# Will this change to a Trainium2 kernel pass its check?

The kernel runs 3 model parts in a row (internlm, longf, tinymoe) on the 8 cores of one Trainium2 chip. It is written with Tile and Bass and kept as a source tree under src/, which a build step joins into one file. The check builds it, runs it in the instruction-level simulator with the race detector on, and compares the outputs with a reference. The source before the change passes.

## The change

~~~diff
--- a/src/common/memory.py
+++ b/src/common/memory.py
@@ -3,6 +3,8 @@
 WEIGHTS2 = CONSTANTS_END
 X_OWN = WEIGHTS2 + 23_040
 Y_ALL = X_OWN + 2560
+FIRST = Y_ALL + 8192
+OWN_ROWS = FIRST + 4096
 BIASES = Y_ALL + 5 * 4096
 WORK = BIASES + 1792
 WORK_END = END
--- a/src/common/stream.py
+++ b/src/common/stream.py
@@ -8,7 +8,7 @@
     src: Any
     queue: str = "sync"
 class Stream:
-    def __init__(self, tc, marks, ring=12, soft=3):
+    def __init__(self, tc, marks, ring=12, soft=6):
         self.tc, self.nc, self.marks, self.count = tc, tc.nc, marks, 0
         self.hard = cycle([tc.alloc_semaphore(f"stream_{n}") for n in range(ring)])
         self.soft = cycle([tc.alloc_semaphore(f"soft_{n}") for n in range(soft)])
--- a/src/internlm/attention.py
+++ b/src/internlm/attention.py
@@ -4,6 +4,7 @@
 from src.common.types import BF16, F32, P
 from src.internlm.config import HEAD, QUERIES, SCALE, TILES
 BANK_TILES = 4
+LATER = (0, TILES - 1)
 def score(k, plan, i, g):
     ring = k.pairs if i < BANK_TILES else k.wide
     out = ring.take("score", [P, i + 1, P], F32)
@@ -13,30 +14,32 @@
         k.nc.tensor.matmul(out[:, first:last, :], lhsT=query, rhs=keys[:, first:last, :], start=True, stop=last <= i)
     chain(k.nc, out[:, i, :], [(k.consts.ident[:], k.consts.upto[:])], start=False)
     return out
+def score_heads(k, plan, i):
+    plan.scores[i] = [score(k, plan, i, g)[:].rearrange("t j r -> t (j r)") for g in range(QUERIES)]
 def begin_weights(k, plan, i):
-    scores = [score(k, plan, i, g)[:].rearrange("t j r -> t (j r)") for g in range(QUERIES)]
     tiles = plan.weighted[i] = [plan.weights.take() for _ in range(QUERIES)]
     flat = [t[:].rearrange("t j r -> t (j r)")[:, : (i + 1) * P] for t in tiles]
     plan.scored[i] = flat, plan.small.take()[:]
-    exponents(k.nc, flat, scores, SCALE, plan.scored[i][1])
+    exponents(k.nc, flat, plan.scores[i], SCALE, plan.scored[i][1])
 def end_weights(k, plan, i):
     normalize(k.nc, *plan.scored[i])
 def weigh(k, plan, i):
+    score_heads(k, plan, i)
     begin_weights(k, plan, i)
     end_weights(k, plan, i)
-def flip_weights(k, plan, i):
+def flip_weights(k, plan, i, engines=("dve", "act")):
     count = i + 1
     turned = plan.weightsT.take()
-    turns = k.pairs if count == TILES else k.turns
-    for g, engine in enumerate(("dve", "act")):
-        bank = turns.take("turn", [P, count, P], BF16)
+    for g, engine in enumerate(engines):
+        bank = (k.flips if i in LATER else k.turns).take("turn", [P, count, P], BF16)
         flip(k.nc, bank, [plan.weighted[i][g][:, j, :] for j in range(count)], k.consts.ident)
         copy(k.nc, engine, turned[:, :count, g, :], bank[:])
     plan.weighted[i] = turned
-def mix_values(k, link, plan, i):
-    out = (k.sums if i == TILES - 1 else k.mixes).take("mix", [HEAD, QUERIES, P], F32)
+def mix_values(k, plan, i):
+    out = (k.sums if i in LATER else k.mixes).take("mix", [HEAD, QUERIES, P], F32)
     chain(k.nc, out[:], [(plan.v[:, j, :], plan.weighted[i][:, j]) for j in range(i + 1)])
-    mix = plan.mix.take()
-    copy(k.nc, "act", mix[:], out[:])
-    link.gather(plan.mix_all[i][:], mix[:], "R e g t -> S e R g t")
+    plan.mixed[i] = plan.mix.take()
+    copy(k.nc, "act", plan.mixed[i][:], out[:])
+def gather_heads(link, plan, i):
+    link.gather(plan.mix_all[i][:], plan.mixed[i][:], "R e g t -> S e R g t")
 
--- a/src/internlm/loads.py
+++ b/src/internlm/loads.py
@@ -2,10 +2,10 @@
 from src.common.types import P
 from src.internlm.config import ANGLE_PARTS, CHUNKS, QUERIES, STEPS, TILES, WEIGHTS
 from src.internlm.tokens import far_columns, near_columns
-def projection_loads(k, plan, c):
+def projection_loads(k, plan, c, weights):
     size = STEPS // CHUNKS
-    for (name, _), tile in zip(WEIGHTS, plan.w[c]):
-        src = k.ins[f"internlm_{name}"][:, :].rearrange("(p s) n -> p s n", s=STEPS)
+    for w in weights:
+        tile, src = plan.w[c][w], k.ins[f"internlm_{WEIGHTS[w][0]}"][:, :].rearrange("(p s) n -> p s n", s=STEPS)
         yield Load(tile, tile[:], src[:, c * size : (c + 1) * size, :])
 def angle_loads(k, plan, part):
     rows = slice(ANGLE_PARTS[part][0] * P, (ANGLE_PARTS[part][-1] + 1) * P)
@@ -15,11 +15,13 @@
     x = [Load(plan.x[i], plan.x[i][:], k.ins["internlm_x"][i * P : (i + 1) * P, :]) for i in range(TILES)]
     yield Load(plan.gain_row, plan.gain_row[:], k.ins["internlm_g_a"][:].unsqueeze(0), "scalar")
     yield x[0]
-    yield from projection_loads(k, plan, 0)
+    yield from projection_loads(k, plan, 0, (1, 2))
     yield x[1]
+    yield from projection_loads(k, plan, 1, (1, 2))
     yield from angle_loads(k, plan, 0)
-    yield from projection_loads(k, plan, 1)
     yield x[2]
+    yield from projection_loads(k, plan, 0, (0,))
+    yield from projection_loads(k, plan, 1, (0,))
     yield from angle_loads(k, plan, 1)
     yield from x[3:]
 def output_loads(k, plan, core):
--- a/src/internlm/output.py
+++ b/src/internlm/output.py
@@ -13,7 +13,7 @@
 def own_first(plan):
     return plan.y_far[:, TILES * FAR_COLUMNS :]
 def project_near(k, link, plan, i):
-    out = project_columns(k, k.outputs, plan, i, plan.w_near, plan.x_near[:, i, :])
+    out = project_columns(k, k.outputs if i else k.lone, plan, i, plan.w_near, plan.x_near[:, i, :])
     if i == 0:
         copy(k.nc, "act", own_first(plan), out[:])
         return
@@ -21,7 +21,7 @@
     copy(k.nc, "dve", y[:], out[:])
     link.gather(plan.y_near[i][:], y[:], "R t c -> S t R c")
 def project_far(k, plan, i):
-    out = project_columns(k, k.far, plan, i, plan.w_far, plan.x_far[:, i, :])
+    out = project_columns(k, k.far if i else k.lone, plan, i, plan.w_far, plan.x_far[:, i, :])
     copy(k.nc, "act", own_far(plan, i), out[:])
 def send_far(link, plan):
     plan.landed = link.to_first([plan.far[:, :, :]], [(lambda rank: plan.far[rank, :, :], plan.y_far[:])])
--- a/src/internlm/plan.py
+++ b/src/internlm/plan.py
@@ -1,5 +1,5 @@
 from src.common.arena import A, B, C, D, Ring
-from src.common.memory import GATHERED, WORK, WORK_END, X_OWN, Y_ALL
+from src.common.memory import FIRST, GATHERED, WORK, WORK_END, X_OWN, Y_ALL
 from src.common.types import BF16, CORES, F32, P
 from src.internlm.config import ANGLE_PARTS, CHUNKS, FAR_COLUMNS, HEAD, NEAR_COLUMNS, PACK, QUERIES, STEPS, TILES, TURNED, WEIGHTS, WIDTH
 class Plan:
@@ -7,13 +7,13 @@
         a = k.arena
         tiles = range(TILES)
         self.x = [a.sbuf("x", [P, WIDTH], BF16, C + 4096 * i, "load-attn1") for i in tiles]
-        size, at, self.w = STEPS // CHUNKS, C + 20_480, []
-        for c in range(CHUNKS):
-            self.w.append([])
-            for name, width in WEIGHTS:
-                self.w[c].append(a.sbuf(name, [P, size, width], BF16, at, "load-attn1"))
-                at += size * width * 2
+        s, self.w = k.area(C + 20_480, C + 36_864), [[None] * len(WEIGHTS) for _ in range(CHUNKS)]
+        for w in (1, 2, 0):
+            for c in range(CHUNKS):
+                name, width = WEIGHTS[w]
+                self.w[c][w] = s.take(name, [P, STEPS // CHUNKS, width], BF16, "load-attn1" if w else "load-attn2")
         self.xT = Ring(a, "xT", [P, STEPS, P], BF16, D, 2, "attn1")
+        self.first_xT = a.sbuf("first_xT", [P, STEPS, P], BF16, FIRST, "attn1-attn2")
         self.mix_all = [a.sbuf("mix_all", [P, CORES, QUERIES, P], BF16, GATHERED + 4096 * i, "load-proj1") for i in tiles]
         s = k.area(D + 28_672, D + 36_864)
         self.w_near = s.take("w_near", [P, CORES, QUERIES, NEAR_COLUMNS], BF16, "load-proj1")
@@ -37,6 +37,7 @@
         ]
         self.root = s.take("root", [P, TILES], F32, "load-attn1")
         self.mean_square = s.take("mean_square", [P, TILES], F32, "load-attn1")
+        self.squares = s.take("squares", [P, 2], F32, "load-attn1")
         self.raw = s.ring("raw", [P, TURNED, HEAD], BF16, 1, "attn1")
         self.qk = s.ring("qk", [P, TURNED, HEAD], BF16, 1, "attn1")
         self.part = s.ring("part", [P, 2, TURNED, HEAD], BF16, 1, "attn1")
@@ -46,7 +47,8 @@
         self.weightsT = s.ring("weightsT", [P, TILES, QUERIES, P], BF16, 1, "attn1")
         self.small = s.ring("small", [P, 4, QUERIES], F32, 4, "attn1")
         self.mix = s.ring("mix", [P, QUERIES, P], BF16, 3, "attn1")
-        self.scaled, self.flipped, self.projected, self.heads, self.scored, self.weighted = {}, {}, {}, {}, {}, {}
+        self.scaled, self.flipped, self.projected, self.raws, self.heads = {}, {}, {}, {}, {}
+        self.scores, self.scored, self.weighted, self.mixed = {}, {}, {}, {}
     def angles_of(self, i):
         part = next(n for n, tiles in enumerate(ANGLE_PARTS) if i in tiles)
         return [t[:, i - ANGLE_PARTS[part][0], :] for t in self.angles[part]]
--- a/src/internlm/qkv.py
+++ b/src/internlm/qkv.py
@@ -1,37 +1,45 @@
 from src.common.evac import copy, scaled
 from src.common.pe import flip
 from src.common.types import ALU, BF16, F32, P
-from src.internlm.config import CHUNKS, HEAD, QKV, STEPS, TURNED
-def project(k, plan, i, steps):
-    if steps[0] == 0:
-        plan.projected[i] = k.heads.take("qkv", [P, QKV], F32)
-    out, xT, size = plan.projected[i], plan.flipped[i], STEPS // CHUNKS
-    for s in steps:
-        at = 0
-        for tile in plan.w[s // size]:
-            width = tile.shape[-1]
-            start, stop = (s, at) == (0, 0), s == STEPS - 1 and at + width == QKV
-            rhs = tile[:, s % size, :]
-            k.nc.tensor.matmul(out[:, at : at + width], lhsT=xT[:, s, :], rhs=rhs, start=start, stop=stop, skip_group_check=True)
-            at += width
-def turn_heads(k, plan, i):
-    nc = k.nc
-    root, qkv = plan.root[:, i : i + 1], plan.projected[i]
-    raw, part, qk = plan.raw.take(), plan.part.take(), plan.qk.take()
-    scaled(nc, "act", raw[:].rearrange("t h e -> t (h e)"), qkv[:, 0 : TURNED * HEAD], root)
-    scaled(nc, "act", plan.v[:, i, :], qkv[:, TURNED * HEAD :], root)
-    pairs, straight, crossed, out = (t.rearrange("t h (two e) -> t h two e", two=2) for t in (raw[:], part[:, 0], part[:, 1], qk[:]))
+from src.internlm.config import CHUNKS, HEAD, QKV, QUERIES, STEPS, TURNED, WEIGHTS
+QUERY, KEY = range(QUERIES), range(QUERIES, TURNED)
+SIZE = STEPS // CHUNKS
+def spot(weight):
+    at = sum(width for _, width in WEIGHTS[:weight])
+    return slice(at, at + WEIGHTS[weight][1])
+def open_bank(k, plan, i):
+    plan.projected[i] = k.heads.take("qkv", [P, QKV], F32)
+def project(k, plan, i, chunk, weights, start, stop):
+    out, xT = plan.projected[i], plan.flipped[i]
+    for n in range(SIZE):
+        for w in weights:
+            first, last = (n, w) == (0, weights[0]), (n, w) == (SIZE - 1, weights[-1])
+            rhs = plan.w[chunk][w][:, n, :]
+            lhsT = xT[:, chunk * SIZE + n, :]
+            k.nc.tensor.matmul(out[:, spot(w)], lhsT=lhsT, rhs=rhs, start=start and first, stop=stop and last, skip_group_check=True)
+def scale_heads(k, plan, i, heads=range(TURNED)):
+    some, root, qkv = slice(heads[0], heads[-1] + 1), plan.root[:, i : i + 1], plan.projected[i]
+    raw = plan.raws[i] = plan.raw.take()
+    wide = qkv[:, heads[0] * HEAD : (heads[-1] + 1) * HEAD]
+    scaled(k.nc, "act", raw[:, some].rearrange("t h e -> t (h e)"), wide, root)
+    if heads[-1] == KEY[0]:
+        scaled(k.nc, "act", plan.v[:, i, :], qkv[:, TURNED * HEAD :], root)
+def turn_heads(k, plan, i, heads=range(TURNED)):
+    nc, count, some = k.nc, len(heads), slice(heads[0], heads[-1] + 1)
+    raw, part, qk = plan.raws[i], plan.part.take(), plan.qk.take()
+    views = (raw[:, some], part[:, 0, some], part[:, 1, some], qk[:, some])
+    pairs, straight, crossed, out = (t.rearrange("t h (two e) -> t h two e", two=2) for t in views)
     cos, sin = plan.angles_of(i)
-    cos = cos.unsqueeze(1).unsqueeze(1).to_broadcast([P, TURNED, 2, HEAD // 2])
-    sin = sin.unsqueeze(1).to_broadcast([P, TURNED, HEAD // 2])
+    cos = cos.unsqueeze(1).unsqueeze(1).to_broadcast([P, count, 2, HEAD // 2])
+    sin = sin.unsqueeze(1).to_broadcast([P, count, HEAD // 2])
     nc.vector.tensor_tensor(straight, pairs, cos, ALU.mult)
     for half in range(2):
         nc.vector.tensor_tensor(crossed[:, :, half, :], pairs[:, :, 1 - half, :], sin, ALU.mult)
     for half, op in enumerate((ALU.subtract, ALU.add)):
         nc.vector.tensor_tensor(out[:, :, half, :], straight[:, :, half, :], crossed[:, :, half, :], op)
     plan.heads[i] = qk
-def flip_heads(k, plan, i):
-    bank = k.flips.take("flip", [P, TURNED, P], BF16)
-    flip(k.nc, bank, [plan.heads[i][:, h, :] for h in range(TURNED)], k.consts.ident)
-    copy(k.nc, "dve", plan.qkT[:, i], bank[:])
+def flip_heads(k, plan, i, heads=range(TURNED)):
+    bank = k.flips.take("flip", [P, len(heads), P], BF16)
+    flip(k.nc, bank, [plan.heads[i][:, h, :] for h in heads], k.consts.ident)
+    copy(k.nc, "dve", plan.qkT[:, i, heads[0] : heads[-1] + 1], bank[:])
 
--- a/src/internlm/tokens.py
+++ b/src/internlm/tokens.py
@@ -18,14 +18,21 @@
 def scale_tokens(k, plan, i):
     plan.scaled[i] = plan.xg.take()
     k.nc.vector.tensor_tensor(plan.scaled[i][:], plan.x[i][:], plan.gain[:], ALU.mult)
+def square_half(k, plan, i, half):
+    columns = slice(half * WIDTH // 2, (half + 1) * WIDTH // 2)
+    mean_square(k.nc, plan.squares[:, half : half + 1], plan.x[i][:, columns], WIDTH, plan.junk.take()[:, columns])
+def add_squares(k, plan, i, core):
+    k.nc.gpsimd.tensor_tensor(plan.mean_square[:, i : i + 1], plan.squares[:, 0:1], plan.squares[:, 1:2], ALU.add)
+    roots(k, plan, i, core)
 def statistics(k, plan, i, core):
-    one = slice(i, i + 1)
-    mean_square(k.nc, plan.mean_square[:, one], plan.x[i][:], WIDTH, plan.junk.take()[:])
-    inverse_root(k.nc, plan.root[:, one], plan.mean_square[:, one], EPS, k.consts.half[:])
+    mean_square(k.nc, plan.mean_square[:, i : i + 1], plan.x[i][:], WIDTH, plan.junk.take()[:])
+    roots(k, plan, i, core)
+def roots(k, plan, i, core):
+    inverse_root(k.nc, plan.root[:, i : i + 1], plan.mean_square[:, i : i + 1], EPS, k.consts.half[:])
     k.nc.gpsimd.tensor_copy(plan.x_near[:, i, :], plan.x[i][:, near_columns(core)])
     k.nc.gpsimd.tensor_copy(plan.x_far[:, i, :], plan.x[i][:, far_columns(core)])
 def flip_tokens(k, plan, i):
-    xT = plan.flipped[i] = plan.xT.take()
+    xT = plan.flipped[i] = plan.xT.take() if i else plan.first_xT
     blocks = plan.scaled[i][:].rearrange("t (p s) -> t s p", s=STEPS)
     for half, engine in enumerate(("dve", "act")):
         bank = k.flips.take("flip", [P, HALF, P], BF16)
--- a/src/longf/plan.py
+++ b/src/longf/plan.py
@@ -1,5 +1,5 @@
 from src.common.arena import D
-from src.common.memory import BIASES, EARLY, GATHERED, LATE, WEIGHTS2, WORK, WORK_END, X_OWN, Y_ALL
+from src.common.memory import BIASES, EARLY, GATHERED, LATE, OWN_ROWS, WEIGHTS2, WORK, WORK_END, X_OWN
 from src.common.types import BF16, CORES, F32, P
 from src.longf.config import HALF, HEADS, HIDDEN_STEPS, NEAR, NEAR_OWN, NEAR_TILES, OWN, QKV, ROWS, STEPS, TILES, TOKENS, WIDTH
 class Plan:
@@ -26,11 +26,11 @@
         s = k.area(WORK, WORK_END - 1760)
         self.mix = s.take("mix2", [P, TOKENS], BF16, "attn2-ffn2")
         self.mix_all = s.take("mix2_all", [P, CORES, OWN], BF16, "attn2-ffn2")
-        self.near_wide = s.ring("near_wide", [NEAR, WIDTH], BF16, 1, "crit2")
         self.scored, self.weighted, self.flipped = {}, {}, {}
     def _near(self, k):
         s = k.area(LATE, LATE + 24_576)
         self.xT = s.ring("x2T", [P, STEPS, P], BF16, 2, "attn2-crit2")
+        self.near_wide = s.ring("near_wide", [NEAR, WIDTH], BF16, 1, "crit2")
         self.near_mix = s.take("near_mix", [P, NEAR], BF16, "attn2-crit2")
         self.near_mix_all = s.take("near_mix_all", [P, CORES, NEAR], BF16, "attn2-crit2")
         self.near_mask = s.take("near_mask", [NEAR, NEAR_TILES * P], BF16, "attn2-crit2")
@@ -44,10 +44,10 @@
         s = k.area(D + 1536, D + 3520)
         self.norms = s.take("norms", [P, 2, HALF], BF16, "attn2-ffn2")
         self.params = s.take("params", [P, 2 * STEPS + 1, 8], F32, "attn2-ffn2")
-        s = k.area(WORK_END - 1760, WORK_END)
+        s = k.area(WORK_END - 1760, WORK_END - 160)
         self.scratch = s.ring("scratch2", [P, 24], F32, 2, "crit2-ffn2")
     def _own(self, k):
-        s = k.area(X_OWN, Y_ALL)
+        s = k.area(OWN_ROWS, OWN_ROWS + 2048)
         self.total = s.take("total2", [P, STEPS, OWN], BF16, "ffn2")
         self.midT = s.take("mid2T", [P, STEPS, OWN], BF16, "ffn2")
         s = k.area(WEIGHTS2, WEIGHTS2 + 4608)
--- a/src/schedule.py
+++ b/src/schedule.py
@@ -9,7 +9,6 @@
 from src.internlm import output as output1
 from src.internlm import qkv as qkv1
 from src.internlm import tokens as tokens1
-from src.internlm.config import STEPS as STEPS1
 from src.internlm.config import TILES as TILES1
 from src.internlm.plan import Plan as Plan1
 from src.longf import attention as attention2
@@ -25,8 +24,7 @@
 from src.tinymoe import tokens as tokens3
 from src.tinymoe.pipeline import Pipeline
 from src.tinymoe.plan import Plan as Plan3
-QUARTER = STEPS1 // 4
-LATER_SENDS = 13
+LATER_SENDS = 14
 class Schedule:
     def __init__(self, k):
         self.k = k
@@ -46,23 +44,43 @@
     def begin(self):
         self.load(loads1.first_loads(self.k, self.one))
         self.core, self.pool_core = self.k.nc.sync.partition_id(), self.k.nc.gpsimd.partition_id()
-        self.connect([t[:] for t in self.one.mix_all[:-1] + [self.one.y_near[i] for i in (1, 2, 3)]], 2 * TILES1 - 3, spare=LATER_SENDS)
+        self.connect([t[:] for t in self.one.mix_all[1:-1] + [self.one.y_near[i] for i in (1, 2, 3)]], 2 * TILES1 - 4, spare=LATER_SENDS)
     def internlm(self):
         k, p = self.k, self.one
+        def kv(i, c):
+            if c == 0:
+                qkv1.open_bank(k, p, i)
+            qkv1.project(k, p, i, c, (1, 2), c == 0, (i, c) == (0, 1))
+        def q(i, c):
+            if (i, c) == (0, 0):
+                qkv1.open_bank(k, p, i)
+            qkv1.project(k, p, i, c, (0,), (i, c) == (0, 0), c == 1)
         return {
             "load_w_o": lambda: self.load(loads1.output_loads(k, p, self.pool_core)),
             "stats": lambda i: tokens1.statistics(k, p, i, self.pool_core),
+            "square": lambda i, half: tokens1.square_half(k, p, i, half),
+            "add_squares": lambda i: tokens1.add_squares(k, p, i, self.pool_core),
             "flip": lambda i: tokens1.flip_tokens(k, p, i),
             "spread_gain": lambda: tokens1.spread_gain(k, p),
             "scale": lambda i: tokens1.scale_tokens(k, p, i),
-            "project": lambda i, q: qkv1.project(k, p, i, range(q * QUARTER, (q + 1) * QUARTER)),
+            "kv": kv,
+            "q": q,
+            "raise_heads": lambda i: qkv1.scale_heads(k, p, i),
+            "raise_key": lambda: qkv1.scale_heads(k, p, 0, qkv1.KEY),
+            "raise_query": lambda: qkv1.scale_heads(k, p, 0, qkv1.QUERY),
             "turn": lambda i: qkv1.turn_heads(k, p, i),
+            "turn_key": lambda: qkv1.turn_heads(k, p, 0, qkv1.KEY),
+            "turn_query": lambda: qkv1.turn_heads(k, p, 0, qkv1.QUERY),
+            "flip_key": lambda: qkv1.flip_heads(k, p, 0, qkv1.KEY),
+            "flip_query": lambda: qkv1.flip_heads(k, p, 0, qkv1.QUERY),
             "flip_heads": lambda i: qkv1.flip_heads(k, p, i),
             "weigh": lambda i: attention1.weigh(k, p, i),
             "begin_weights": lambda i: attention1.begin_weights(k, p, i),
             "end_weights": lambda i: attention1.end_weights(k, p, i),
-            "flip_weights": lambda i: attention1.flip_weights(k, p, i),
-            "mix": lambda i: attention1.mix_values(k, self.link, p, i),
+            "flip_weights": lambda i, *engines: attention1.flip_weights(k, p, i, engines or ("dve", "act")),
+            "score": lambda i: attention1.score_heads(k, p, i),
+            "mix": lambda i: (attention1.mix_values(k, p, i), i and attention1.gather_heads(self.link, p, i)),
+            "send_first": lambda: attention1.gather_heads(self.link, p, 0),
             "near_out": lambda i: output1.project_near(k, self.link, p, i),
             "far_out": lambda i: output1.project_far(k, p, i),
             "send_far": lambda: output1.send_far(self.link, p),
@@ -72,8 +90,8 @@
     def longf(self):
         k, p = self.k, self.two
         def near_links():
-            arrivals = (p.near_mix_all, p.near_parts, p.near_out_rows, self.one.mix_all[-1], self.one.y_near[4])
-            self.connect([t[:] for t in arrivals], 5, "near")
+            arrivals = (p.near_mix_all, p.near_parts, p.near_out_rows, self.one.mix_all[-1], self.one.y_near[4], self.one.mix_all[0])
+            self.connect([t[:] for t in arrivals], 6, "near")
         def last_links():
             arrivals = (p.mix_all, p.midT_all, *p.parts, self.three.parts, self.three.y_all)
             self.connect([*(t[:] for t in arrivals), self.one.far[:, :, :]], 8, "last")
--- a/src/score.py
+++ b/src/score.py
@@ -10,8 +10,20 @@
 spread_gain = step("spread_gain")
 scale = step("scale")
 load_w_o = step("load_w_o")
-project = step("project")
+kv = step("kv")
+q = step("q")
+raise_heads = step("raise_heads")
+raise_key = step("raise_key")
+raise_query = step("raise_query")
 turn = step("turn")
+turn_key = step("turn_key")
+turn_query = step("turn_query")
+flip_key = step("flip_key")
+flip_query = step("flip_query")
+score = step("score")
+square = step("square")
+add_squares = step("add_squares")
+send_first = step("send_first")
 flip_heads = step("flip_heads")
 weigh = step("weigh")
 flip_weights = step("flip_weights")
@@ -63,14 +75,13 @@
 load_lower = step("load_lower")
 INTERNLM = (
     spread_gain(), wake(20), scale(0), flip(0), stats(0), load_biases(), load_rows(),
-    project(0, 0), project(0, 1), scale(1), flip(1), stats(1), scale(2), project(0, 2), project(0, 3), turn(0), load_w_o(), stats(2),
-    load_heads(), project(1, 0), project(1, 1), flip(2), project(1, 2), scale(3), flip_heads(0), weigh(0), project(1, 3),
-    turn(1), stats(3),
-    project(2, 0), project(2, 1), flip_heads(1), flip_weights(0), flip(3), weigh(1), mix(0), project(2, 2), scale(4),
-    project(2, 3), turn(2), stats(4), late_consts(),
-    project(3, 0), flip_heads(2), flip_weights(1), project(3, 1), mix(1), weigh(2), flip(4), project(3, 2), project(3, 3),
-    turn(3), flip_weights(2), project(4, 0), flip_heads(3), mix(2), weigh(3), project(4, 1), project(4, 2), project(4, 3),
-    flip_weights(3), turn(4), mix(3), near_out(1), flip_heads(4), begin_weights(4), near_out(2), end_weights(4), near_out(3),
+    kv(0, 0), scale(1), flip(1), stats(1), kv(0, 1), raise_key(), turn_key(), scale(2), load_w_o(), load_heads(),
+    kv(1, 0), kv(1, 1), flip_key(), flip(2), stats(2), q(1, 0), q(1, 1), scale(3), raise_heads(1), turn(1), kv(2, 0),
+    flip(3), stats(3), kv(2, 1), flip_heads(1), q(2, 0), score(1), begin_weights(1), q(2, 1), raise_heads(2), end_weights(1), turn(2),
+    kv(3, 0), late_consts(), kv(3, 1), flip_weights(1), scale(4), q(3, 0), flip_heads(2), mix(1), q(3, 1), raise_heads(3),
+    score(2), begin_weights(2), turn(3), square(4, 0), flip(4), flip_heads(3), end_weights(2), score(3), flip_weights(2, "act", "act"),
+    begin_weights(3), kv(4, 0), mix(2), kv(4, 1), end_weights(3), flip_weights(3), square(4, 1), add_squares(4), q(4, 0), mix(3), q(4, 1),
+    raise_heads(4), turn(4), near_out(1), flip_heads(4), score(4), begin_weights(4), near_out(2), end_weights(4), near_out(3),
 )
 CROSSING = (
     links(0), near_consts(), flip2(0), project2(0), flip2(1), flip_heads2(0), project2(1), flip2(2), mark(1),
@@ -78,19 +89,19 @@
 )
 LONGF = (
     near_attend(0), mix(4), near_attend(1), near(0), warm(2), near_attend(2), near_attend(3),
-    flip_rows(), weigh2(0), mark(2), load_small(), load_lift(0, 1, after=2), load_lift(1, after=2), near_out(4),
+    flip_rows(), weigh2(0), mark(2), load_small(), load_lift(0, 1, after=2), load_lift(1, after=2), q(0, 0), q(0, 1), raise_query(), turn_query(),
+    near_out(4),
     near(1), far_out(3), near(2), far_out(2), near(3), near(4), near(5), near(6), mark_sent(4), load_lower(0, after=4),
-    weigh2(1), merge_gains(), far_out(4),
-    near(7), far_out(0), near(8), mark_sent(3), flip2(3), project2(3), load_lift(2, after=3), flip_heads2(3), near_out(0),
-    load_own(),
+    flip_query(), score(0), merge_gains(), begin_weights(0), far_out(4), end_weights(0), flip_weights(0), mix(0),
+    near(7), near(8), send_first(), mark_sent(3), flip2(3), project2(3), load_lift(2, after=3), flip_heads2(3), weigh2(1), load_own(),
 )
 TINYMOE = (
     flip3(), keep3(), far_out(1), links(1), weigh2(2), lift(0, 0), flip_weights2(0), lift(0, 1), mix2(0), flip_weights2(1), weigh2(3),
     lift(0, 2), mix2(1), flip_weights2(2), lift(0, 3), mix2(2), flip_weights2(3), lift(1, 0), mix2(3), own(0), load_lower(1), load_lift(3),
-    load_lower(2), scales(), send_far(), lift(1, 1), lift(1, 2), factors(), gate(0), lift(1, 3), gate(1),
+    load_lower(2), scales(), lift(1, 1), lift(1, 2), factors(), gate(0), lift(1, 3), gate(1),
     spread_norm(0), spread_norm(1), lower(0), lift(2, 0), lift(2, 1), own(1), lift(2, 2), lift(2, 3), own(2), mark_sent(6),
-    load_lower(3, after=6), load_lift(4), load_lower(4), gate(2), lower(1), expert(3), own_lift(0), own_lift(1), own_lift(2),
-    lower(3), own_lower(0), own_lower(1), own_lower(2), own(3), own_lower(3), own_lower(4), own_lower(5), own(4),
+    load_lower(3, after=6), load_lift(4), load_lower(4), gate(2), lower(1), expert(3), far_out(0), near_out(0), send_far(), own_lift(0), own_lift(1),
+    own_lift(2), lower(3), own_lower(0), own_lower(1), own_lower(2), own(3), own_lower(3), own_lower(4), own_lower(5), own(4),
     store_near(1, 2, 3, 4), store_far(), lift(4), gate(4), own(5), lower(4), finish(0), own(6), own(7), finish(1), finish(2),
 )
 
--- a/src/tinymoe/plan.py
+++ b/src/tinymoe/plan.py
@@ -33,10 +33,11 @@
         self.yT = d.take("yT", [P, source, TOKENS], BF16, "moe-moe2")
         self.squares = d.take("squares", [P, source, TOKENS], BF16, "moe")
         self.hidden = k.area(D, D + 1536).ring("hidden3", [P, HIDDEN_STEPS, TOKENS], BF16, 2, "moe-moe2")
+        s = k.area(WORK_END - 160, WORK_END)
         self.gain_raw = s.take("gain3", [P, STEPS // 2, 2], BF16, "attn2-moe2")
         self.merged = s.take("merged", [P, 2, STEPS], F32, "attn2-moe2")
         self.gates = s.take("gates", [TOKENS, EXPERTS], BF16, "attn2-moe2")
-        s = k.area(GATHERED, GATHERED + 10_240)
+        s = k.area(GATHERED + 4096, GATHERED + 12_288)
         self.parts = s.take("parts3", [TOKENS, CORES, COLUMNS], BF16, "ffn2-out")
         self.y_all = s.take("y3_all", [TOKENS, CORES, COLUMNS], BF16, "ffn2-out")
         self.total = s.take("total3", [TOKENS, COLUMNS], BF16, "ffn2-out")
~~~

## Review

The diff places FIRST and OWN_ROWS inside the Y_ALL range and moves near_wide, gain_raw and parts3 to new offsets, and adds first_xT. Which tiles and areas in src/ are placed by those region names?

~~~text
$ grep -rnE 'GATHERED|WORK_END|X_OWN|Y_ALL|WEIGHTS2|BIASES|\bEARLY\b|\bLATE\b|CONSTANTS_END|\bFIRST\b|OWN_ROWS' src
src/tinymoe/plan.py:2:from src.common.memory import GATHERED, WORK, WORK_END
src/tinymoe/plan.py:21:        s = k.area(WORK + 2048, WORK_END - 1760)
src/tinymoe/plan.py:28:        d = k.area(D + 3520, GATHERED)
src/tinymoe/plan.py:39:        s = k.area(GATHERED, GATHERED + 10_240)
src/internlm/plan.py:2:from src.common.memory import GATHERED, WORK, WORK_END, X_OWN, Y_ALL
src/internlm/plan.py:17:        self.mix_all = [a.sbuf("mix_all", [P, CORES, QUERIES, P], BF16, GATHERED + 4096 * i, "load-proj1") for i in tiles]
src/internlm/plan.py:22:        s = k.area(X_OWN, Y_ALL)
src/internlm/plan.py:26:            i: a.sbuf("y_near", [P, CORES, NEAR_COLUMNS], BF16, Y_ALL + 1536 * (i - 1), "load-attn2") for i in tiles if i
src/internlm/plan.py:28:        self.y_far = a.sbuf("y_far", [P, PACK], BF16, Y_ALL + 6144, "load-attn2")
src/internlm/plan.py:34:        s = k.area(WORK, WORK_END)
src/common/memory.py:2:from src.common.program import CONSTANTS_END
src/common/memory.py:3:WEIGHTS2 = CONSTANTS_END
src/common/memory.py:4:X_OWN = WEIGHTS2 + 23_040
src/common/memory.py:5:Y_ALL = X_OWN + 2560
src/common/memory.py:6:BIASES = Y_ALL + 5 * 4096
src/common/memory.py:7:WORK = BIASES + 1792
src/common/memory.py:8:WORK_END = END
src/common/memory.py:9:EARLY = C
src/common/memory.py:10:LATE = C + 12_288
src/common/memory.py:11:GATHERED = D + 8192
src/common/program.py:5:CONSTANTS_END = SMALL + 1088
src/common/program.py:10:        self.consts = Consts(self.nc, Area(self.arena, SMALL, CONSTANTS_END))
src/common/program.py:28:    def area(self, start=CONSTANTS_END, end=END):
src/longf/plan.py:2:from src.common.memory import BIASES, EARLY, GATHERED, LATE, WEIGHTS2, WORK, WORK_END, X_OWN, Y_ALL
src/longf/plan.py:8:        s = k.area(WEIGHTS2, X_OWN)
src/longf/plan.py:13:        s = k.area(BIASES, WORK)
src/longf/plan.py:20:        s = k.area(EARLY, LATE)
src/longf/plan.py:26:        s = k.area(WORK, WORK_END - 1760)
src/longf/plan.py:32:        s = k.area(LATE, LATE + 24_576)
src/longf/plan.py:47:        s = k.area(WORK_END - 1760, WORK_END)
src/longf/plan.py:50:        s = k.area(X_OWN, Y_ALL)
src/longf/plan.py:53:        s = k.area(WEIGHTS2, WEIGHTS2 + 4608)
src/longf/plan.py:57:        s = k.area(WEIGHTS2 + 4608, WEIGHTS2 + 13_824)
src/longf/plan.py:59:        s = k.area(GATHERED + 12_288, GATHERED + 20_480)
~~~

The grep listed the placements: src/internlm/plan.py lines 17-34 hold mix_all, the X_OWN area, y_near and y_far at Y_ALL plus 6144. PACK decides whether y_far reaches FIRST. What are the sizes, phases and neighbours of the tiles in src/internlm/plan.py?

~~~text
$ cat -n src/internlm/plan.py | sed -n '1,60p'
1	from src.common.arena import A, B, C, D, Ring
2	from src.common.memory import GATHERED, WORK, WORK_END, X_OWN, Y_ALL
3	from src.common.types import BF16, CORES, F32, P
4	from src.internlm.config import ANGLE_PARTS, CHUNKS, FAR_COLUMNS, HEAD, NEAR_COLUMNS, PACK, QUERIES, STEPS, TILES, TURNED, WEIGHTS, WIDTH
5	class Plan:
6	    def __init__(self, k):
7	        a = k.arena
8	        tiles = range(TILES)
9	        self.x = [a.sbuf("x", [P, WIDTH], BF16, C + 4096 * i, "load-attn1") for i in tiles]
10	        size, at, self.w = STEPS // CHUNKS, C + 20_480, []
11	        for c in range(CHUNKS):
12	            self.w.append([])
13	            for name, width in WEIGHTS:
14	                self.w[c].append(a.sbuf(name, [P, size, width], BF16, at, "load-attn1"))
15	                at += size * width * 2
16	        self.xT = Ring(a, "xT", [P, STEPS, P], BF16, D, 2, "attn1")
17	        self.mix_all = [a.sbuf("mix_all", [P, CORES, QUERIES, P], BF16, GATHERED + 4096 * i, "load-proj1") for i in tiles]
18	        s = k.area(D + 28_672, D + 36_864)
19	        self.w_near = s.take("w_near", [P, CORES, QUERIES, NEAR_COLUMNS], BF16, "load-proj1")
20	        self.w_far = s.take("w_far", [P, CORES, QUERIES, FAR_COLUMNS], BF16, "load-proj1")
21	        self.y = Ring(a, "y", [P, NEAR_COLUMNS], BF16, B + 24_576, 3, "proj1-attn2")
22	        s = k.area(X_OWN, Y_ALL)
23	        self.x_near = s.take("x_near", [P, TILES, NEAR_COLUMNS], BF16, "load-proj1")
24	        self.x_far = s.take("x_far", [P, TILES, FAR_COLUMNS], BF16, "load-proj1")
25	        self.y_near = {
26	            i: a.sbuf("y_near", [P, CORES, NEAR_COLUMNS], BF16, Y_ALL + 1536 * (i - 1), "load-attn2") for i in tiles if i
27	        }
28	        self.y_far = a.sbuf("y_far", [P, PACK], BF16, Y_ALL + 6144, "load-attn2")
29	        self.far = k.nc.dram_tensor("far", [CORES, P, PACK], BF16)
30	        self.junk = Ring(a, "junk", [P, WIDTH], BF16, A + 24_576, 1, "load-attn1")
31	        self.xg = Ring(a, "xg", [P, WIDTH], BF16, A + 28_672, 2, "load-attn1")
32	        self.gain = a.sbuf("gain", [P, WIDTH], BF16, B + 25_600, "load-attn1")
33	        self.gain_row = a.sbuf("gain_row", [1, WIDTH], BF16, B + 29_696, "load")
34	        s = k.area(WORK, WORK_END)
35	        self.angles = [
36	            [s.take(name, [P, len(part), HEAD // 2], BF16, "load-attn1") for name in ("cos", "sin")] for part in ANGLE_PARTS
37	        ]
38	        self.root = s.take("root", [P, TILES], F32, "load-attn1")
39	        self.mean_square = s.take("mean_square", [P, TILES], F32, "load-attn1")
40	        self.raw = s.ring("raw", [P, TURNED, HEAD], BF16, 1, "attn1")
41	        self.qk = s.ring("qk", [P, TURNED, HEAD], BF16, 1, "attn1")
42	        self.part = s.ring("part", [P, 2, TURNED, HEAD], BF16, 1, "attn1")
43	        self.qkT = s.take("qkT", [P, TILES, TURNED, P], BF16, "attn1")
44	        self.v = s.take("v", [P, TILES, HEAD], BF16, "attn1")
45	        self.weights = s.ring("weights", [P, TILES, P], BF16, 2, "attn1")
46	        self.weightsT = s.ring("weightsT", [P, TILES, QUERIES, P], BF16, 1, "attn1")
47	        self.small = s.ring("small", [P, 4, QUERIES], F32, 4, "attn1")
48	        self.mix = s.ring("mix", [P, QUERIES, P], BF16, 3, "attn1")
49	        self.scaled, self.flipped, self.projected, self.heads, self.scored, self.weighted = {}, {}, {}, {}, {}, {}
50	    def angles_of(self, i):
51	        part = next(n for n, tiles in enumerate(ANGLE_PARTS) if i in tiles)
52	        return [t[:, i - ANGLE_PARTS[part][0], :] for t in self.angles[part]]
~~~

Those lines showed y_near and y_far, with y_far starting at Y_ALL plus 6144 and sized by PACK, and qkT, v, weights and root at WORK. Tile 0's late steps use WORK bytes while LONGF runs. What do longf's tiles place at WORK, C, D and Y_ALL, per src/longf/plan.py?

~~~text
$ cat -n src/longf/plan.py | sed -n '5,68p'
5	class Plan:
6	    def __init__(self, k):
7	        a = k.arena
8	        s = k.area(WEIGHTS2, X_OWN)
9	        self.w_qkv = s.take("w2_qkv", [P, STEPS, QKV], BF16, "load-attn2")
10	        self.w_o = s.take("w2_o", [P, STEPS, WIDTH], BF16, "load-ffn2")
11	        self.w_up = s.take("w2_up", [P, STEPS, HIDDEN_STEPS * P], BF16, "load-ffn2")
12	        self.w_down = s.take("w2_down", [P, HIDDEN_STEPS, WIDTH], BF16, "load-ffn2")
13	        s = k.area(BIASES, WORK)
14	        self.rows = s.take("rows", [ROWS, WIDTH], BF16, "load-ffn2")
15	        self.b_up = s.take("b_up", [HIDDEN_STEPS, P], BF16, "load-ffn2")
16	        self._attention(k)
17	        self._near(k)
18	        self._own(k)
19	    def _attention(self, k):
20	        s = k.area(EARLY, LATE)
21	        self.weights = s.ring("weights2", [P, 3, P], BF16, 4, "attn2-crit2")
22	        self.weightsT = s.ring("weights2T", [P, 3, P], BF16, 4, "attn2-crit2")
23	        self.small = s.ring("small2", [P, 4, HEADS], F32, 4, "attn2-crit2")
24	        self.qkv = s.take("qkv2", [P, TILES, QKV], BF16, "attn2-crit2")
25	        self.qkT = s.take("qk2T", [P, 2, TOKENS], BF16, "attn2-crit2")
26	        s = k.area(WORK, WORK_END - 1760)
27	        self.mix = s.take("mix2", [P, TOKENS], BF16, "attn2-ffn2")
28	        self.mix_all = s.take("mix2_all", [P, CORES, OWN], BF16, "attn2-ffn2")
29	        self.near_wide = s.ring("near_wide", [NEAR, WIDTH], BF16, 1, "crit2")
30	        self.scored, self.weighted, self.flipped = {}, {}, {}
31	    def _near(self, k):
32	        s = k.area(LATE, LATE + 24_576)
33	        self.xT = s.ring("x2T", [P, STEPS, P], BF16, 2, "attn2-crit2")
34	        self.near_mix = s.take("near_mix", [P, NEAR], BF16, "attn2-crit2")
35	        self.near_mix_all = s.take("near_mix_all", [P, CORES, NEAR], BF16, "attn2-crit2")
36	        self.near_mask = s.take("near_mask", [NEAR, NEAR_TILES * P], BF16, "attn2-crit2")
37	        self.picks = [s.take("pick", [P, NEAR], BF16, "attn2-crit2") for _ in range(2)]
38	        self.near_hidden = s.take("near_hidden", [P, HIDDEN_STEPS, NEAR], BF16, "crit2")
39	        self.near_midT = s.take("near_midT", [P, STEPS, NEAR], BF16, "crit2")
40	        self.near_parts = s.take("near_parts", [NEAR, WIDTH], BF16, "attn2-crit2")
41	        self.near_rows = s.take("near_rows", [NEAR_OWN, WIDTH], BF16, "crit2")
42	        self.near_out_rows = s.take("near_out_rows", [NEAR, WIDTH], BF16, "attn2-crit2")
43	        self.near_owners = s.take("near_owners", [NEAR, NEAR_OWN], BF16, "attn2-crit2")
44	        s = k.area(D + 1536, D + 3520)
45	        self.norms = s.take("norms", [P, 2, HALF], BF16, "attn2-ffn2")
46	        self.params = s.take("params", [P, 2 * STEPS + 1, 8], F32, "attn2-ffn2")
47	        s = k.area(WORK_END - 1760, WORK_END)
48	        self.scratch = s.ring("scratch2", [P, 24], F32, 2, "crit2-ffn2")
49	    def _own(self, k):
50	        s = k.area(X_OWN, Y_ALL)
51	        self.total = s.take("total2", [P, STEPS, OWN], BF16, "ffn2")
52	        self.midT = s.take("mid2T", [P, STEPS, OWN], BF16, "ffn2")
53	        s = k.area(WEIGHTS2, WEIGHTS2 + 4608)
54	        self.hidden = s.take("hidden2", [P, HIDDEN_STEPS, TOKENS], BF16, "ffn2-out")
55	        self.wide = s.take("wide2", [P, HALF], BF16, "ffn2-out")
56	        self.y = s.take("y2", [P, HALF], BF16, "ffn2-out")
57	        s = k.area(WEIGHTS2 + 4608, WEIGHTS2 + 13_824)
58	        self.part = [s.take("part2", [P, CORES, STEPS // 2, OWN], BF16, "moe") for _ in range(2)]
59	        s = k.area(GATHERED + 12_288, GATHERED + 20_480)
60	        self.midT_all = s.take("mid2T_all", [P, CORES, STEPS, OWN], BF16, "attn2-ffn2")
61	        self.x_own = s.take("x2_own", [P, HALF], BF16, "attn2-ffn2")
62	        self.eighth = s.take("b_down_eighth", [P, STEPS], F32, "attn2-ffn2")
63	        s = k.area(D + 28_672, D + 36_864)
64	        self.parts = [s.take("parts2", [P, CORES, STEPS // 2 * OWN], BF16, "attn2-ffn2") for _ in range(2)]
~~~

The first grep gave no values for PACK, STEPS, TILES, HEAD, NEAR, OWN, CHUNKS, A, B, C, D and END, which enter offsets and sizes in the changed plans. What are their values in src/?

~~~text
$ grep -rnE '^(A|B|C|D|A, B.*|SMALL|END|PACK|STEPS|TILES|CHUNKS|WEIGHTS|WIDTH|HEAD|HEADS|HIDDEN_STEPS|QUERIES|TURNED|QKV|NEAR_COLUMNS|FAR_COLUMNS|ANGLE_PARTS|NEAR|OWN|NEAR_OWN|NEAR_TILES|HALF|TOKENS|ROWS|EXPERTS|COLUMNS|KV)\b.*=|^    def (sbuf|psum|area|take|ring|overlap|free|place|bank)|Ring\(|\.open\(|\.close\(' src
grep: Trailing backslash
~~~

No grep result came for the constants, as the pattern was malformed, so sizes stay unread. Lines 63-64 of src/longf/plan.py place parts2 at D plus 28672, as src/internlm/plan.py lines 18-20 do w_near and w_far; near_out(0) and far_out(0) now come after own(1) and own(2). Who connects, writes and reads parts2, w_near and mix_all?

~~~text
$ grep -rnE 'parts\b|part\[|project_columns|w_near|w_far|mix_all|connect\(|"own"|"lower"|"mark|own_first|near_wide|^(A|B|C|D|SMALL|END|PACK|STEPS|OWN|TOKENS|NEAR|HALF|FAR_COLUMNS|NEAR_COLUMNS|WIDTH)\b.*=|^A, B' src
src/tinymoe/tokens.py:39:        nc.vector.tensor_scalar_mul(plan.scales[:, n, :], k.consts.ident[:TOKENS, :TOKENS], part[:])
src/tinymoe/config.py:1:TOKENS = 96
src/tinymoe/config.py:2:WIDTH = 1536
src/tinymoe/config.py:6:STEPS = WIDTH // 128
src/tinymoe/output.py:2:from src.common.norms import add_parts
src/tinymoe/output.py:7:        copy(k.nc, "act", plan.part[:, c * BANK_COLUMNS : (c + 1) * BANK_COLUMNS], bank[:])
src/tinymoe/output.py:9:    link.scatter(plan.parts[:], plan.part[:], "R t (S c) -> S t R c")
src/tinymoe/output.py:11:    add_parts(k.nc, plan.total[:], plan.parts[:])
src/tinymoe/plan.py:40:        self.parts = s.take("parts3", [TOKENS, CORES, COLUMNS], BF16, "ffn2-out")
src/score.py:38:own = step("own")
src/score.py:42:mark = step("mark")
src/score.py:43:mark_sent = step("mark_sent")
src/score.py:59:lower = step("lower")
src/schedule.py:37:    def connect(self, outs, sends, stream=None, spare=0):
src/schedule.py:49:        self.connect([t[:] for t in self.one.mix_all[:-1] + [self.one.y_near[i] for i in (1, 2, 3)]], 2 * TILES1 - 3, spare=LATER_SENDS)
src/schedule.py:75:            arrivals = (p.near_mix_all, p.near_parts, p.near_out_rows, self.one.mix_all[-1], self.one.y_near[4])
src/schedule.py:76:            self.connect([t[:] for t in arrivals], 5, "near")
src/schedule.py:78:            arrivals = (p.mix_all, p.midT_all, *p.parts, self.three.parts, self.three.y_all)
src/schedule.py:79:            self.connect([*(t[:] for t in arrivals), self.one.far[:, :, :]], 8, "last")
src/schedule.py:90:            lambda: near.sum_parts(k, p),
src/schedule.py:103:            lambda: own.scatter_parts(self.link, p, 0),
src/schedule.py:104:            lambda: own.scatter_parts(self.link, p, 1),
src/schedule.py:110:            "mark": lambda n: k.marks.pass_by(k.nc.tensor, n),
src/schedule.py:111:            "mark_sent": lambda n: k.marks.pass_by(k.nc.gpsimd, n),
src/schedule.py:132:            "own": lambda n: own_steps[n](),
src/schedule.py:172:            "lower": lower,
src/internlm/tokens.py:7:HALF = STEPS // 2
src/internlm/config.py:1:TOKENS = 640
src/internlm/config.py:2:WIDTH = 2048
src/internlm/config.py:8:STEPS = WIDTH // 128
src/internlm/config.py:15:NEAR_COLUMNS = READ // 8
src/internlm/config.py:16:FAR_COLUMNS = (WIDTH - READ) // 8
src/internlm/config.py:17:PACK = TILES * FAR_COLUMNS + NEAR_COLUMNS
src/internlm/output.py:6:def project_columns(k, banks, plan, i, w, x):
src/internlm/output.py:8:    heads = [(plan.mix_all[i][:, r, g, :], w[:, r, g, :]) for r in range(CORES) for g in range(QUERIES)]
src/internlm/output.py:13:def own_first(plan):
src/internlm/output.py:16:    out = project_columns(k, k.outputs, plan, i, plan.w_near, plan.x_near[:, i, :])
src/internlm/output.py:18:        copy(k.nc, "act", own_first(plan), out[:])
src/internlm/output.py:24:    out = project_columns(k, k.far, plan, i, plan.w_far, plan.x_far[:, i, :])
src/internlm/output.py:41:        k.nc.sync.dma_start(out=out[0:P, 0:NEAR_COLUMNS], in_=own_first(plan))
(80 lines in all)
~~~

The grep named schedule.py lines 49 and 75-79 as the connects of mix_all and parts2, and lines 103-104 as scatter_parts, but left constants of longf unshown. Which index of own scatters parts2 (schedule.py lines 30 to 109)?

~~~text
$ cat -n src/schedule.py | sed -n '30,109p'
30	class Schedule:
31	    def __init__(self, k):
32	        self.k = k
33	        self.one, self.two, self.three = Plan1(k), Plan2(k), Plan3(k)
34	        self.links = ExitStack()
35	        self.link = self.mark = None
36	        self.steps = self.internlm() | self.longf() | self.tinymoe()
37	    def connect(self, outs, sends, stream=None, spare=0):
38	        self.links.close()
39	        self.link = self.links.enter_context(exchange(self.k.tc, outs, sends, stream, spare))
40	    def play(self, steps):
41	        for step in steps:
42	            self.mark = step.after
43	            self.steps[step.name](*step.numbers)
44	    def load(self, loads):
45	        self.k.stream.load(loads, self.mark)
46	    def begin(self):
47	        self.load(loads1.first_loads(self.k, self.one))
48	        self.core, self.pool_core = self.k.nc.sync.partition_id(), self.k.nc.gpsimd.partition_id()
49	        self.connect([t[:] for t in self.one.mix_all[:-1] + [self.one.y_near[i] for i in (1, 2, 3)]], 2 * TILES1 - 3, spare=LATER_SENDS)
50	    def internlm(self):
51	        k, p = self.k, self.one
52	        return {
53	            "load_w_o": lambda: self.load(loads1.output_loads(k, p, self.pool_core)),
54	            "stats": lambda i: tokens1.statistics(k, p, i, self.pool_core),
55	            "flip": lambda i: tokens1.flip_tokens(k, p, i),
56	            "spread_gain": lambda: tokens1.spread_gain(k, p),
57	            "scale": lambda i: tokens1.scale_tokens(k, p, i),
58	            "project": lambda i, q: qkv1.project(k, p, i, range(q * QUARTER, (q + 1) * QUARTER)),
59	            "turn": lambda i: qkv1.turn_heads(k, p, i),
60	            "flip_heads": lambda i: qkv1.flip_heads(k, p, i),
61	            "weigh": lambda i: attention1.weigh(k, p, i),
62	            "begin_weights": lambda i: attention1.begin_weights(k, p, i),
63	            "end_weights": lambda i: attention1.end_weights(k, p, i),
64	            "flip_weights": lambda i: attention1.flip_weights(k, p, i),
65	            "mix": lambda i: attention1.mix_values(k, self.link, p, i),
66	            "near_out": lambda i: output1.project_near(k, self.link, p, i),
67	            "far_out": lambda i: output1.project_far(k, p, i),
68	            "send_far": lambda: output1.send_far(self.link, p),
69	            "store_near": lambda *tiles: output1.store_near(k, p, tiles),
70	            "store_far": lambda: output1.store_far(k, self.link, p),
71	        }
72	    def longf(self):
73	        k, p = self.k, self.two
74	        def near_links():
75	            arrivals = (p.near_mix_all, p.near_parts, p.near_out_rows, self.one.mix_all[-1], self.one.y_near[4])
76	            self.connect([t[:] for t in arrivals], 5, "near")
77	        def last_links():
78	            arrivals = (p.mix_all, p.midT_all, *p.parts, self.three.parts, self.three.y_all)
79	            self.connect([*(t[:] for t in arrivals), self.one.far[:, :, :]], 8, "last")
80	        group = attention2.near_group()
81	        tile = attention2.tile_group
82	        near_steps = (
83	            lambda: near.begin_projection(k, p, self.one),
84	            lambda: near.end_projection(k, p),
85	            lambda: near.norm_mid(k, p),
86	            lambda: near.flip_mid(k, p),
87	            lambda: near.lift(k, p),
88	            lambda: near.begin_lower(k, p),
89	            lambda: near.lower(k, self.link, p),
90	            lambda: near.sum_parts(k, p),
91	            lambda: near.norm_sums(k, self.link, p),
92	        )
93	        near_attention = (
94	            lambda: attention2.score_heads(k, p, group),
95	            lambda: attention2.soften(k, p, group),
96	            lambda: attention2.flip_weights(k, p, group),
97	            lambda: (attention2.mix_values(k, p, group, p.near_mix[:]), attention2.gather_near(self.link, p)),
98	        )
99	        own_steps = (
100	            lambda: attention2.scatter_own(self.link, p),
101	            lambda: own.project(k, p),
102	            lambda: own.gather_mid(k, self.link, p),
103	            lambda: own.scatter_parts(self.link, p, 0),
104	            lambda: own.scatter_parts(self.link, p, 1),
105	            lambda: own.add(k, p),
106	            lambda: own.finish(k, p),
107	            lambda: own.send(self.link, p),
108	        )
109	        return {
~~~

Lines 99-108 of schedule.py make own(3) and own(4) the parts2 scatters, issued after far_out(0) and near_out(0), while links(1) lists parts2 as arrivals (line 78) before them. Line 39 leaves the readiness protocol to exchange. What do src/common's exchange lines say of outs, sends and spare?

~~~text
$ grep -rnE . src/common/exchange.py
1:from contextlib import contextmanager
2:from src.common import first
3:from src.common.types import CHIP
4:class Exchange:
5:    def __init__(self, tc, handle, spare):
6:        self.tc, self.handle, self.used = tc, handle, spare
7:    def _send(self, out, src, **pattern):
8:        sem = self.handle.sems[self.used]
9:        self.used += 1
10:        got = self.handle.remote_dma_broadcast_einops(out, src, remote_sem=sem, **pattern)
11:        self.handle.wait_inc(sem, got, acquire=[out])
12:    def to_first(self, wholes, pairs):
13:        sem = self.handle.sems[self.used]
14:        self.used += 1
15:        return sem, first.send(self.tc, self.handle, sem, pairs), wholes
16:    def collect(self, received, store, *queues):
17:        first.collect(self.tc, self.handle, received, store, *queues)
18:    def gather(self, out, src, pattern, **sizes):
19:        self._send(out, src, repeat=pattern, sizes=sizes)
20:    def scatter(self, out, src, pattern, **sizes):
21:        self._send(out, src, rearrange=pattern, sizes=sizes)
22:@contextmanager
23:def exchange(tc, outs, sends, stream=None, spare=0):
24:    with tc.collective(replica_groups=CHIP, shared_outs=outs, sems=sends + spare, stream=stream) as handle:
25:        yield Exchange(tc, handle, spare)
~~~

The lines of src/common/exchange.py show that exchange, which connect enters, opens tc.collective with shared_outs and that _send acquires its out at the wait; they give no readiness rule. In lib/concourse, how does collective treat shared_outs?

~~~text
$ grep -rnE 'shared_outs|acquire=|def (collective|wait_inc|alloc_sbuf|release_overl|alloc_at|overlap)|handshake|entry_barrier' lib/concourse
(library or docs, not printed)
~~~

The lib grep showed sites of collective in lib/concourse/kernels/custom_comms and a rendezvous in bass_interp.py, but not the rule for shared_outs, which stays open. In docs/, what is written on shared_outs and on tiles whose bytes overlap?

~~~text
$ grep -rnE 'shared_outs|acquire=|acquire\b.*(tile|out)|sbuf\(.*(at|offset|address)|overlap.*(tile|bytes|address)|(tile|bytes|address).*overlap' docs
(library or docs, not printed)
~~~

The docs grep pointed to docs/trainium-docs/programming-models/02-tile.md, lines 48 and 87: overlapping placed tiles get a wait at the later tile's first write, and line 87 names shared_outs beside release=. For parts2 over w_near and w_far, what does the page say if the older tile is still read?

~~~text
$ cat -n docs/trainium-docs/programming-models/02-tile.md | sed -n '46,100p'
(library or docs, not printed)
~~~

The page says that the first write of a tile placed with offset= waits for the last use of tiles written earlier on its bytes; whether the arena places tiles this way was not shown. How does src/common/arena.py, imported by the plans, place tiles and use the phase strings?

~~~text
$ cat -n src/common/arena.py | sed -n '1,75p'
1	from math import prod
2	from src.common.types import BYTES
3	SLOT = 36_864
4	A, B, C, D = (n * SLOT for n in range(4))
5	SMALL = 4 * SLOT
6	END = 212_800
7	BANK = 2048
8	PHASES = ("load", "attn1", "proj1", "attn2", "crit2", "ffn2", "moe", "moe2", "out")
9	def size_of(shape, dtype):
10	    return -(-prod(shape[1:]) * BYTES[dtype] // 32) * 32
11	class Arena:
12	    def __init__(self, tc, stack):
13	        self.pool = stack.enter_context(tc.sbuf_pool(name="arena", bufs=1))
14	        self.banks = stack.enter_context(tc.psum_pool(name="banks", bufs=1))
15	        self.spots = []
16	        self.count = 0
17	    def fresh(self, name):
18	        self.count += 1
19	        return f"{name}_{self.count}"
20	    def claim(self, name, at, size, life):
21	        first, last = (PHASES.index(x) for x in (life.split("-") * 2)[:2])
22	        assert at % 32 == 0 and at + size <= END, (name, at, size)
23	        for other, lo, hi, since, until in self.spots:
24	            clash = at < hi and lo < at + size and first <= until and since <= last
25	            assert not clash, f"{name} and {other} share bytes"
26	        self.spots.append((name, at, at + size, first, last))
27	    def put(self, name, shape, dtype, at):
28	        label = self.fresh(name)
29	        return self.pool.tile(list(shape), dtype, name=label, tag=label, offset=at)
30	    def sbuf(self, name, shape, dtype, at, life):
31	        self.claim(name, at, size_of(shape, dtype), life)
32	        return self.put(name, shape, dtype, at)
33	    def psum(self, name, shape, dtype, bank):
34	        assert bank + -(-prod(shape[1:]) * BYTES[dtype] // BANK) <= 8, name
35	        label = self.fresh(name)
36	        return self.banks.tile(list(shape), dtype, name=label, tag=label, offset=bank * BANK)
37	class Area:
38	    def __init__(self, arena, start, end):
39	        self.arena, self.at, self.end = arena, start, end
40	    def _room(self, name, shape, dtype, count=1):
41	        at = self.at
42	        self.at += size_of(shape, dtype) * count
43	        assert self.at <= self.end, f"{name} ends at {self.at}, past {self.end}"
44	        return at
45	    def take(self, name, shape, dtype, life):
46	        return self.arena.sbuf(name, shape, dtype, self._room(name, shape, dtype), life)
47	    def ring(self, name, shape, dtype, count, life):
48	        return Ring(self.arena, name, shape, dtype, self._room(name, shape, dtype, count), count, life)
49	class Banks:
50	    def __init__(self, arena, banks, width=1):
51	        self.arena, self.places, self.turn = arena, banks[::width], 0
52	    def take(self, name, shape, dtype):
53	        bank = self.places[self.turn % len(self.places)]
54	        self.turn += 1
55	        return self.arena.psum(name, shape, dtype, bank)
56	class Ring:
57	    def __init__(self, arena, name, shape, dtype, at, count, life):
58	        self.arena, self.name, self.shape, self.dtype, self.at, self.count, self.turn = arena, name, list(shape), dtype, at, count, 0
59	        self.size = size_of(shape, dtype)
60	        arena.claim(name, at, self.size * count, life)
61	    def take(self):
62	        at = self.at + self.size * (self.turn % self.count)
63	        self.turn += 1
64	        return self.arena.put(self.name, self.shape, self.dtype, at)
~~~

Arena lines 20-32 compare bytes and stated phases, not the order of use, and hand the tile to pool.tile with an offset, so later near_out(0) reads pass the assert. The lib grep pointed to lib/concourse/kernels/custom_comms/integration.py line 7088. How does the collective there treat shared_outs?

~~~text
$ cat -n lib/concourse/kernels/custom_comms/integration.py | sed -n '7088,7167p'
(library or docs, not printed)
~~~

The last lines describe another function named collective, so they did not show how shared_outs claims its bytes; that it claims them stays likely, from 02-tile.md lines 48 and 87. What remains to learn is whether near_out(0) and far_out(0), moved behind links(1), leave w_near and w_far locked in a cycle with parts2.

## Verdict

1. The change moves near_out(0) and far_out(0) from LONGF, ahead of links(1), to TINYMOE after expert(3). Both read w_near or w_far through project_columns (src/internlm/output.py 8, 16, 24).
2. w_near starts at D+28_672, and w_far right after it (src/internlm/plan.py 18-20). parts2 starts on the same byte (src/longf/plan.py 63-64). Arena.claim compares declared phases, load-proj1 against attn2-ffn2, so its assert stays silent.
3. links(1) lists parts2 in the arrivals it gives to tc.collective as shared_outs (src/schedule.py 78-79, src/common/exchange.py 24). Before, far_out(1) was the last such reader and stood ahead of links(1). Now far_out(0) and near_out(0) stand behind it.
4. The first write of a tile placed with offset= waits for the last use of tiles written earlier on its bytes (02-tile.md 48). Opening the link therefore likely waits for near_out(0) and far_out(0). Those likely follow own(1) on the matmul engine, and own(1) likely needs the mix2_all arrival of own(0) over that same link. This is a cycle.
5. Closed by lines: first_xT begins past y_far's start, inside Y_ALL, with claim asserting overlaps; parts3 moves to GATHERED+4096, clear of mix_all[0].
6. Open: PSUM bank turns of flips, lone and heads, the semaphore spare of 14, and WORK bytes shared with scratch2. The sources of the shared_outs rule were not read. The cycle weighs most: deadlock.

Forecast: deadlock.

## The check

~~~text
tile_stack_internlm_longf_tinymoe.py: 40 modules, 1543 lines
E   concourse.bass_interp.DeadlockException: Deadlock detected!
E   Tile parts2_77_187 (needed by I-1872, InstRemoteDMABroadcastHostgenTriggerAnt from src/common/exchange.py:24) is waiting for a slot of tag 'parts2_77' (without tag= or offset=, a tile's tag is its name) of pool 'arena' (bufs=1); live tiles on the bytes of that tag's free slots: w_near_24_134.
E   Tile parts2_78_188 (needed by I-1872, InstRemoteDMABroadcastHostgenTriggerAnt from src/common/exchange.py:24) is waiting for a slot of tag 'parts2_78' (without tag= or offset=, a tile's tag is its name) of pool 'arena' (bufs=1); live tiles on the bytes of that tag's free slots: w_far_25_135.
E   Tile down_90_200 (needed by I-3784, InstRemoteWaitInc from src/common/stream.py:19) is waiting for a slot of tag 'down_90' (without tag= or offset=, a tile's tag is its name) of pool 'arena' (bufs=1); live tiles on the bytes of that tag's free slots: down_81_191.
E   If tiles on the same bytes must be live at the same time, give one of them other bytes, for example with offset= or a larger ring window.
Core 0 deadlocked waiting for tile slot parts2_77_187 (space=SB, bytes=393216, tag=Some("parts2_77_arena_97")) in I-1872
Core 0 deadlocked waiting for tile slot parts2_78_188 (space=SB, bytes=393216, tag=Some("parts2_78_arena_97")) in I-1872
Core 0 deadlocked waiting for tile slot down_90_200 (space=SB, bytes=1572864, tag=Some("down_90_arena_97")) in I-3784
(cores stuck: [0]; every core's waits and its program are in check.log)
1 failed
~~~

## Finding the cause

The message names parts2_77 and parts2_78, of 393216 bytes over 128 partitions, which is 3072 each, behind w_near and w_far. Y_ALL plus 14336 up to BIASES looks unclaimed after the change, 6144 bytes. Which lines of src/ place tiles, and does any use those bytes?

~~~text
$ grep -rnE '\.area\(|\.sbuf\(|Ring\(|arena\.|\.tile\(|offset=|OWN_ROWS|Y_ALL' src
src/tinymoe/experts.py:42:    return [k.arena.psum("down3", [TOKENS, BANK_COLUMNS], F32, bank) for bank in (1, 6, 7)][: WIDTH // BANK_COLUMNS]
src/tinymoe/plan.py:18:            self.gate.append(a.sbuf("gate", [P, STEPS, HIDDEN], BF16, lift, lift_life))
src/tinymoe/plan.py:19:            self.up.append(a.sbuf("up", [P, STEPS, HIDDEN], BF16, lift + MATRIX, lift_life))
src/tinymoe/plan.py:20:            self.down.append(a.sbuf("down", [P, HIDDEN_STEPS, WIDTH], BF16, lower, lower_life))
src/tinymoe/plan.py:21:        s = k.area(WORK + 2048, WORK_END - 1760)
src/tinymoe/plan.py:28:        d = k.area(D + 3520, GATHERED)
src/tinymoe/plan.py:35:        self.hidden = k.area(D, D + 1536).ring("hidden3", [P, HIDDEN_STEPS, TOKENS], BF16, 2, "moe-moe2")
src/tinymoe/plan.py:36:        s = k.area(WORK_END - 160, WORK_END)
src/tinymoe/plan.py:40:        s = k.area(GATHERED + 4096, GATHERED + 12_288)
src/tinymoe/plan.py:44:        self.part = a.sbuf("part3", [TOKENS, WIDTH], BF16, C, "moe2-out")
src/schedule.py:133:            "warm": lambda n, bank=0: keep_warm(k.nc, k.arena.psum("warm", [P, 512], F32, bank)[:], p.w_o[:, 0, 0:512], 2 * n),
src/internlm/plan.py:2:from src.common.memory import FIRST, GATHERED, WORK, WORK_END, X_OWN, Y_ALL
src/internlm/plan.py:9:        self.x = [a.sbuf("x", [P, WIDTH], BF16, C + 4096 * i, "load-attn1") for i in tiles]
src/internlm/plan.py:10:        s, self.w = k.area(C + 20_480, C + 36_864), [[None] * len(WEIGHTS) for _ in range(CHUNKS)]
src/internlm/plan.py:15:        self.xT = Ring(a, "xT", [P, STEPS, P], BF16, D, 2, "attn1")
src/internlm/plan.py:16:        self.first_xT = a.sbuf("first_xT", [P, STEPS, P], BF16, FIRST, "attn1-attn2")
src/internlm/plan.py:17:        self.mix_all = [a.sbuf("mix_all", [P, CORES, QUERIES, P], BF16, GATHERED + 4096 * i, "load-proj1") for i in tiles]
src/internlm/plan.py:18:        s = k.area(D + 28_672, D + 36_864)
src/internlm/plan.py:21:        self.y = Ring(a, "y", [P, NEAR_COLUMNS], BF16, B + 24_576, 3, "proj1-attn2")
src/internlm/plan.py:22:        s = k.area(X_OWN, Y_ALL)
src/internlm/plan.py:26:            i: a.sbuf("y_near", [P, CORES, NEAR_COLUMNS], BF16, Y_ALL + 1536 * (i - 1), "load-attn2") for i in tiles if i
src/internlm/plan.py:28:        self.y_far = a.sbuf("y_far", [P, PACK], BF16, Y_ALL + 6144, "load-attn2")
src/internlm/plan.py:30:        self.junk = Ring(a, "junk", [P, WIDTH], BF16, A + 24_576, 1, "load-attn1")
src/internlm/plan.py:31:        self.xg = Ring(a, "xg", [P, WIDTH], BF16, A + 28_672, 2, "load-attn1")
src/internlm/plan.py:32:        self.gain = a.sbuf("gain", [P, WIDTH], BF16, B + 25_600, "load-attn1")
src/internlm/plan.py:33:        self.gain_row = a.sbuf("gain_row", [1, WIDTH], BF16, B + 29_696, "load")
src/internlm/plan.py:34:        s = k.area(WORK, WORK_END)
src/common/arena.py:29:        return self.pool.tile(list(shape), dtype, name=label, tag=label, offset=at)
src/common/arena.py:36:        return self.banks.tile(list(shape), dtype, name=label, tag=label, offset=bank * BANK)
src/common/arena.py:46:        return self.arena.sbuf(name, shape, dtype, self._room(name, shape, dtype), life)
src/common/arena.py:48:        return Ring(self.arena, name, shape, dtype, self._room(name, shape, dtype, count), count, life)
src/common/arena.py:55:        return self.arena.psum(name, shape, dtype, bank)
src/common/arena.py:60:        arena.claim(name, at, self.size * count, life)
src/common/arena.py:64:        return self.arena.put(self.name, self.shape, self.dtype, at)
src/common/memory.py:5:Y_ALL = X_OWN + 2560
src/common/memory.py:6:FIRST = Y_ALL + 8192
src/common/memory.py:7:OWN_ROWS = FIRST + 4096
src/common/memory.py:8:BIASES = Y_ALL + 5 * 4096
src/longf/plan.py:2:from src.common.memory import BIASES, EARLY, GATHERED, LATE, OWN_ROWS, WEIGHTS2, WORK, WORK_END, X_OWN
src/longf/plan.py:8:        s = k.area(WEIGHTS2, X_OWN)
(51 lines in all)
~~~

The lines shown place y_near, y_far and first_xT around Y_ALL, cut off at 40 of 51. The message also names down_90 behind down_81. Where does src/tinymoe/plan.py, from the lines 18-21 just listed, place gate, up, down and the rest, and do they meet w_near, w_far or Y_ALL?

~~~text
$ cat -n src/tinymoe/plan.py | sed -n '1,46p'
1	from src.common.arena import A, B, C, D
2	from src.common.memory import GATHERED, WORK, WORK_END
3	from src.common.types import BF16, CORES, F32, P
4	from src.tinymoe.config import COLUMNS, EXPERTS, HIDDEN, HIDDEN_STEPS, SOURCE_WIDTH, STEPS, TOKENS, WIDTH
5	MATRIX = 12_288
6	PLACES = (
7	    (A, "attn1-moe", A + 2 * MATRIX, "attn2-moe"),
8	    (B, "load-moe", B + 2 * MATRIX, "crit2-moe"),
9	    (C + MATRIX, "ffn2-moe", C, "moe"),
10	    (A, "moe2", A + 2 * MATRIX, "moe2"),
11	    (B, "moe2", B + 2 * MATRIX, "moe2"),
12	)
13	class Plan:
14	    def __init__(self, k):
15	        a = k.arena
16	        self.gate, self.up, self.down = [], [], []
17	        for lift, lift_life, lower, lower_life in PLACES:
18	            self.gate.append(a.sbuf("gate", [P, STEPS, HIDDEN], BF16, lift, lift_life))
19	            self.up.append(a.sbuf("up", [P, STEPS, HIDDEN], BF16, lift + MATRIX, lift_life))
20	            self.down.append(a.sbuf("down", [P, HIDDEN_STEPS, WIDTH], BF16, lower, lower_life))
21	        s = k.area(WORK + 2048, WORK_END - 1760)
22	        self.gated = s.ring("gated", [P, HIDDEN_STEPS, TOKENS], F32, 2, "moe-moe2")
23	        self.lifted = s.ring("lifted", [P, HIDDEN_STEPS, TOKENS], F32, 2, "moe-moe2")
24	        self.hT = s.take("hT", [P, STEPS, TOKENS], BF16, "moe-moe2")
25	        self.root = s.take("root3", [P, TOKENS], F32, "moe-moe2")
26	        self.factor = s.take("factor", [P, EXPERTS, TOKENS], F32, "moe-moe2")
27	        source = SOURCE_WIDTH // P
28	        d = k.area(D + 3520, GATHERED)
29	        self.scale = d.take("scale3", [TOKENS, 1], F32, "moe")
30	        self.high = d.take("high", [TOKENS, 1], BF16, "moe")
31	        self.low = d.take("low", [TOKENS, 1], F32, "moe")
32	        self.scales = d.take("scales", [TOKENS, 2, TOKENS], BF16, "moe")
33	        self.yT = d.take("yT", [P, source, TOKENS], BF16, "moe-moe2")
34	        self.squares = d.take("squares", [P, source, TOKENS], BF16, "moe")
35	        self.hidden = k.area(D, D + 1536).ring("hidden3", [P, HIDDEN_STEPS, TOKENS], BF16, 2, "moe-moe2")
36	        s = k.area(WORK_END - 160, WORK_END)
37	        self.gain_raw = s.take("gain3", [P, STEPS // 2, 2], BF16, "attn2-moe2")
38	        self.merged = s.take("merged", [P, 2, STEPS], F32, "attn2-moe2")
39	        self.gates = s.take("gates", [TOKENS, EXPERTS], BF16, "attn2-moe2")
40	        s = k.area(GATHERED + 4096, GATHERED + 12_288)
41	        self.parts = s.take("parts3", [TOKENS, CORES, COLUMNS], BF16, "ffn2-out")
42	        self.y_all = s.take("y3_all", [TOKENS, CORES, COLUMNS], BF16, "ffn2-out")
43	        self.total = s.take("total3", [TOKENS, COLUMNS], BF16, "ffn2-out")
44	        self.part = a.sbuf("part3", [TOKENS, WIDTH], BF16, C, "moe2-out")
~~~

Lines 6-43 of src/tinymoe/plan.py put nothing at D plus 28672 or at Y_ALL in PLACES or its areas. The same change runs near_out(0) and far_out(0) on k.lone after lower(0), while down3 holds banks 1, 6 and 7. Which banks are lone, flips, sums and the others?

~~~text
$ grep -rnE 'Banks\(|self\.(lone|flips|sums|turns|mixes|wide|pairs|heads|outputs|far) =|k\.(lone|flips|sums|turns|heads|outputs|far|wide|pairs|mixes)\b|psum\(' src
src/tinymoe/tokens.py:19:        bank = k.flips.take("flip", [P, SOURCE_STEPS // 2, TOKENS], BF16)
src/tinymoe/tokens.py:32:    total = k.sums.take("squares", [TOKENS, 1], F32)
src/tinymoe/tokens.py:43:    root = k.sums.take("root", [P, TOKENS], F32)
src/tinymoe/tokens.py:46:    factor = k.sums.take("factor", [P, EXPERTS, TOKENS], F32)
src/tinymoe/experts.py:42:    return [k.arena.psum("down3", [TOKENS, BANK_COLUMNS], F32, bank) for bank in (1, 6, 7)][: WIDTH // BANK_COLUMNS]
src/schedule.py:132:            "wake": lambda n: keep_warm(k.nc, k.flips.take("warm", [P, P], F32)[:], k.consts.ident[:], n),
src/schedule.py:133:            "warm": lambda n, bank=0: keep_warm(k.nc, k.arena.psum("warm", [P, 512], F32, bank)[:], p.w_o[:, 0, 0:512], 2 * n),
src/schedule.py:167:                self.sums = experts3.output_banks(k)
src/internlm/tokens.py:38:        bank = k.flips.take("flip", [P, HALF, P], BF16)
src/internlm/output.py:16:    out = project_columns(k, k.outputs if i else k.lone, plan, i, plan.w_near, plan.x_near[:, i, :])
src/internlm/output.py:24:    out = project_columns(k, k.far if i else k.lone, plan, i, plan.w_far, plan.x_far[:, i, :])
src/internlm/plan.py:29:        self.far = k.nc.dram_tensor("far", [CORES, P, PACK], BF16)
src/internlm/plan.py:50:        self.scaled, self.flipped, self.projected, self.raws, self.heads = {}, {}, {}, {}, {}
src/internlm/attention.py:9:    ring = k.pairs if i < BANK_TILES else k.wide
src/internlm/attention.py:34:        bank = (k.flips if i in LATER else k.turns).take("turn", [P, count, P], BF16)
src/internlm/attention.py:39:    out = (k.sums if i in LATER else k.mixes).take("mix", [HEAD, QUERIES, P], F32)
src/internlm/qkv.py:11:    plan.projected[i] = k.heads.take("qkv", [P, QKV], F32)
src/internlm/qkv.py:42:    bank = k.flips.take("flip", [P, len(heads), P], BF16)
src/common/arena.py:33:    def psum(self, name, shape, dtype, bank):
src/common/arena.py:55:        return self.arena.psum(name, shape, dtype, bank)
src/common/program.py:13:        self.flips = Banks(self.arena, [0, 1])
src/common/program.py:14:        self.spread = Banks(self.arena, [2, 3, 4, 5])
src/common/program.py:15:        self.pairs = Banks(self.arena, [2, 3])
src/common/program.py:16:        self.wide = Banks(self.arena, [2, 3, 4, 5], width=2)
src/common/program.py:17:        self.turns = Banks(self.arena, [5, 4])
src/common/program.py:18:        self.mixes = Banks(self.arena, [5])
src/common/program.py:19:        self.heads = Banks(self.arena, [6, 7])
src/common/program.py:20:        self.outputs = Banks(self.arena, [7])
src/common/program.py:21:        self.far = Banks(self.arena, [6, 7])
src/common/program.py:22:        self.near = Banks(self.arena, [2, 3])
src/common/program.py:23:        self.scores = Banks(self.arena, [4, 5, 0, 1, 4, 5, 4, 5, 4, 5])
src/common/program.py:24:        self.sums = Banks(self.arena, [6, 7])
src/common/program.py:25:        self.lifts = Banks(self.arena, [2, 3, 4, 5])
src/common/program.py:26:        self.lone = Banks(self.arena, [0])
src/common/program.py:27:        self.own = Banks(self.arena, [0, 4, 5])
src/longf/params.py:8:    bank = k.flips.take("flip", [P, BLOCKS, 8], BF16)
src/longf/tokens.py:9:    bank = k.flips.take("flip", [P, STEPS, P], BF16)
src/longf/near.py:41:        bank = k.flips.take("flip", [P, STEPS // 2, NEAR], BF16)
src/longf/near.py:48:    bank = k.sums.take("near_hidden", [P, HIDDEN_STEPS, NEAR], F32)
src/longf/plan.py:55:        self.wide = s.take("wide2", [P, HALF], BF16, "ffn2-out")
(48 lines in all)
~~~

The banks read in src/common/program.py put lone on bank 0, outside banks 1, 6 and 7 of down3, so this late move is clear of them. What remains to learn is whether giving parts2 the 6144 bytes between OWN_ROWS plus 2048 and BIASES cures the slot wait and reveals another fault.

The message says parts2_77 and parts2_78, needed by the trigger of exchange.py line 24, wait for bytes that w_near_24 and w_far_25 still hold. The change moved near_out(0) and far_out(0) in src/score.py from LONGF, ahead of links(1), to TINYMOE after expert(3). They read w_near and w_far at D+28_672 (src/internlm/plan.py 18-20), and parts2 starts on that byte (src/longf/plan.py 63-64). links(1) names parts2 in shared_outs, so its trigger waits for the last of those readers. Those readers are issued behind links(1), with own(1), own(2) and other steps in between; which of these holds them up is not shown. down_90 waits on down_81 likely as a consequence. Arena.claim compares declared phases and saw no clash.

~~~diff
--- a/src/longf/plan.py
+++ b/src/longf/plan.py
@@ -60,6 +60,6 @@
         self.midT_all = s.take("mid2T_all", [P, CORES, STEPS, OWN], BF16, "attn2-ffn2")
         self.x_own = s.take("x2_own", [P, HALF], BF16, "attn2-ffn2")
         self.eighth = s.take("b_down_eighth", [P, STEPS], F32, "attn2-ffn2")
-        s = k.area(D + 28_672, D + 36_864)
+        s = k.area(OWN_ROWS + 2048, BIASES)
         self.parts = [s.take("parts2", [P, CORES, STEPS // 2 * OWN], BF16, "attn2-ffn2") for _ in range(2)]
 
~~~

The build likely gets past the slot wait, since parts2 takes 2 times 3072 bytes from Y_ALL+14_336 to BIASES at Y_ALL+20_480, bytes that no placement read so far claims. The check then likely passes.

~~~text
tile_stack_internlm_longf_tinymoe.py: 40 modules, 1543 lines
Relative error of output 0 in the simulator: 3.709e-03
Relative error of output 1 in the simulator: 7.009e-03
Relative error of output 2 in the simulator: 7.950e-03
1 passed
~~~

## Why

The change moved near_out(0) and far_out(0) in src/score.py behind links(1), while w_near and w_far still shared bytes from D+28_672 on with parts2, which links(1) lists in shared_outs. The build stopped with a deadlock: parts2_77 and parts2_78, needed by the trigger from src/common/exchange.py:24, waited for bytes still held by w_near_24 and w_far_25. Moving only parts2, to OWN_ROWS + 2048, made the check pass. The down_90 wait on down_81 vanished with the same edit; the runs do not isolate its cause, nor what behind links(1) held up the two late readers. In the source before and in these runs, parts2 on the bytes of w_near and w_far held with all readers of those tiles ahead of links(1) and failed with two behind it, while separate bytes held with the two behind.

Read before the verdict: src/internlm/plan.py:1-60, src/longf/plan.py:5-68, src/schedule.py:30-109, docs/trainium-docs/programming-models/02-tile.md:46-100, src/common/arena.py:1-75, lib/concourse/kernels/custom_comms/integration.py:7088-7167.
